# Will this change to a Trainium2 kernel pass its check?

The kernel runs 3 model parts in a row (eva02, sana, gemma270) on the 8 cores of one Trainium2 chip. It is written with Tile and Bass and kept as a source tree under src/, which a build step joins into one file. The check builds it, runs it in the instruction-level simulator with the race detector on, and compares the outputs with a reference. The source before the change passes.

## The change

~~~diff
--- a/src/eva02/layer.py
+++ b/src/eva02/layer.py
@@ -72,7 +72,7 @@
     rope.combine(m, L, "k", 1, 4, act)
     norm_in.turn_weight_parts(m, L, "v", 7, act)
     m.preload("Exp")
-def rest(m, L, cols, rows, with_half, beside_norm):
+def rest(m, L, cols, rows, with_half, beside_norm, at_end):
     clear_old(m, L)
     marks = project.project(m, L)
     project.moments(m, L, marks)
@@ -84,14 +84,16 @@
     L.zh_at, L.zhT_at = {}, {}
     hidden.normalize(m, L, 1)
     ffn.begin_down(m, rows, 2)
-    beside_norm()
+    back = beside_norm()
     warm.keep(m, 6, 3, L.half_at[1])
     hidden.turned(m, L, 1, cols, (4, 5, 6), (m.act, m.dve, m.act))
+    back()
     hidden.normalize(m, L, 0)
     own_turned = lambda half: half == 0 and hidden.turned(m, L, 0, cols, (7, 4, 5), (m.act, m.dve, m.act))
     marks = ffn.down(m, L, 1, 0, own_turned)
     part_at = pair.send_sums(m, "part", L.part_peer, L.part, C.SPANS, marks, 0)
     m.stream.hold("s_q0", part_at)
     marks = ffn.down(m, L, 0, 2)
+    at_end()
     L.y_at = pair.finish(m, L.x1, L.part_peer, part_at, L.y, C.SPANS, marks, 2, with_half)
 
--- a/src/eva02/project.py
+++ b/src/eva02/project.py
@@ -10,7 +10,6 @@
         a, b = half * 512, half * 512 + 512
         dense.begin(m, half, 512, rows.row("eva02_b_o", a, b), (0, m.const["eye"], L.own[:, a:b]))
     beside()
-    warm.keep(m, 6, 6)
 def project(m, L):
     marks = []
     views = [m.stream.use(f"e_o{i}") for i in range(3)]
--- a/src/gemma270/cache.py
+++ b/src/gemma270/cache.py
@@ -1,11 +1,13 @@
 from src.common import turn
 from src.gemma270 import config as C
 GROUPS = [(b, t, min(t + 4, C.TILES)) for b in range(C.SEQS) for t in range(0, C.TILES, 4)]
-def turn_keys(m, L, group, bank, lane):
+def turn_keys(m, L, group, bank):
     b, t0, t1 = GROUPS[group]
     sources = [L.k[:, b, t, f, :] for t in range(t0, t1) for f in range(2)]
     done = turn.blocks(m, bank, sources, [L.kv_at["k", b]])
     src = m.psum.half_words(bank, len(sources) * 128)
     dst = L.k[:, b, t0:t1, :, :].rearrange("p t f e -> p (t f e)")
-    L.keys_at = getattr(L, "keys_at", []) + [turn.out_plain(m, lane, dst, src, bank, done)]
+    def back(lane):
+        L.keys_at = getattr(L, "keys_at", []) + [turn.out_plain(m, lane, dst, src, bank, done)]
+    return back
 
--- a/src/sana/layer.py
+++ b/src/sana/layer.py
@@ -1,26 +1,31 @@
 from src.common import pair, warm
 from src.sana import config as C, ffn, mix, norm_in, project, qkv
-def to_norm(m, L, cols, rows, beside_norm, beside_state):
+def to_shares(m, L, cols, rows, beside_norm):
     L.m1.close(C.EPS)
-    qkv.begin(m, rows)
+    qkv.begin(m, rows, ("k", 2), ("v", 0))
     beside_norm()
-    warm.keep(m, 7, 2, L.m1.joined)
+    warm.keep(m, 5, 4)
     norm_in.turned(m, L, cols)
     m.dve.mark(m.nc.vector.memset(L.part, 0.0))
     qkv.keys(m, L, rows)
     qkv.values(m, L, rows)
     qkv.state(m, L)
-    got = mix.trade(m, L)
-    mix.total(m, L, got)
+    L.shares_at = mix.trade(m, L)
+def from_shares(m, L, cols, rows, beside_state, beside_norm):
+    mix.total(m, L, L.shares_at)
     qkv.queries(m, L, cols)
     beside_state()
-    warm.keep(m, 7, 6)
     project.begin(m, L, rows, 0, 1)
     mix.shares(m, L, lambda: project.begin(m, L, rows, 2))
     ffn.clear_old(m, L)
     project.project(m, L)
-def from_norm(m, L, cols, rows):
+    back = beside_norm()
+    warm.keep(m, 1, 3)
+    project.close(m, L)
+    warm.keep(m, 1, 2, L.m2.joined)
     project.turned(m, L, cols)
+    back()
+    m.stream.hold("s_down1", L.peer_at)
     ffn.up(m, L, cols)
     part_at = pair.send_sums(m, "s_part", L.part_peer, L.sent, C.SPANS, ffn.down(m, L, rows, 1, 4), 4)
     L.y_at = pair.finish(m, L.x1, L.part_peer, part_at, L.y, C.SPANS, ffn.down(m, L, rows, 0, 0), 0)
--- a/src/sana/project.py
+++ b/src/sana/project.py
@@ -1,5 +1,5 @@
 from concourse import mybir
-from src.common import dense, turn, warm
+from src.common import dense, turn
 from src.common.norm import Moments
 from src.sana import config as C
 OP = mybir.AluOpType
@@ -20,9 +20,8 @@
         m.act.wait(L.m2.piece(c, m.psum.bank(bank, C.CHUNK), done))
         L.x1_at.append(m.act.mark(m.nc.scalar.copy(L.x1[:, a:b], m.psum.bank(bank, C.CHUNK))))
         m.bank_free(L.x1_at[-1], bank)
-    warm.keep(m, 1, 4)
+def close(m, L):
     L.m2.close(C.EPS)
-    warm.keep(m, 1, 2, L.m2.joined)
 def turned(m, L, cols):
     m.act.wait(cols.ready)
     m.dve.wait(cols.ready, *L.x1_at)
--- a/src/sana/qkv.py
+++ b/src/sana/qkv.py
@@ -7,8 +7,8 @@
 OPEN = [("k", 0), ("k", 1), ("k", 2), ("v", 0)]
 def term(rows, n, c):
     return rows.row(f"sana_b_{n}", c * C.CHUNK, (c + 1) * C.CHUNK)
-def begin(m, rows):
-    for n, c in OPEN:
+def begin(m, rows, *which):
+    for n, c in which:
         dense.begin(m, BANKS[n] + c, C.CHUNK, term(rows, n, c))
 def chunk(m, L, rows, n, c):
     w = m.stream.use(f"s_{n}{c}")
--- a/src/schedule.py
+++ b/src/schedule.py
@@ -1,5 +1,5 @@
 from concourse import mybir
-from src.common import consts, order
+from src.common import consts, order, warm
 from src.common.arena import Shelf
 from src.common.exchange import Exchange
 from src.common.machine import Machine
@@ -8,7 +8,7 @@
 from src.eva02.plan import Plan as EvaPlan, loads as eva_loads
 from src.gemma270 import cache, layer as gemma, tables as gemma_tables
 from src.gemma270.plan import Plan as GemmaPlan, cols as gemma_cols, load_cache, loads as gemma_loads
-from src.sana import layer as sana, norm_in
+from src.sana import layer as sana, norm_in, qkv as sana_qkv
 from src.sana.plan import Plan as SanaPlan, loads as sana_loads
 EVA_COLS = [("eva02_g_m", 8), ("eva02_b_m", 8), ("eva02_g_hid", 11), ("eva02_b_hid", 11), ("eva02_b_q", 1), ("eva02_b_k", 1), ("eva02_b_v", 1)]
 SANA_COLS = [("sana_g_a", 9), ("sana_b_a", 9), ("sana_g_m", 9), ("sana_b_m", 9), ("sana_b_q", 9), ("sana_b_mup", 12)]
@@ -59,35 +59,39 @@
         load_cache(m, G, "k", E.early_free)
         load_cache(m, G, "v", [], [0])
         m.sp.wait(hello)
-        turn_keys = lambda groups, banks, lane=m.act: [cache.turn_keys(m, G, n, bank, lane) for n, bank in zip(groups, banks)]
-        project.trade(m, E, rows, lambda: turn_keys((0, 1, 2, 3), (2, 3, 4, 5), m.dve))
+        def turn_keys(groups, banks, *lanes):
+            back = [cache.turn_keys(m, G, n, bank) for n, bank in zip(groups, banks)]
+            return lambda: [write(lane) for write, lane in zip(back, lanes)]
+        project.trade(m, E, rows, lambda: turn_keys((0, 1), (2, 3), m.dve, m.act)())
+        scols.turn(4)
+        gcols.turn(5)
         m.sp.wait(E.recv_at)
         m.stream.issue(upto="e_down3")
-        scols.turn(3)
-        gcols.turn(4)
-        eva02.rest(m, E, cols, rows, lambda half, mark: norm_in.moments(m, S, half, mark), lambda: turn_keys([4], [7]))
+        with_half = lambda half, mark: norm_in.moments(m, S, half, mark)
+        at_end = lambda: (sana_qkv.begin(m, rows, ("k", 0), ("k", 1)), warm.keep(m, 6, 3))
+        eva02.rest(m, E, cols, rows, with_half, lambda: turn_keys([2], [7], m.act), at_end)
         load_cache(m, G, "v", [E.own_free], [1])
         m.stream.issue(upto="s_up0")
-    with m.section("sana"):
+    with m.section("sana_shares"):
         m.preload("Gelu_apprx_tanh")
         there = []
         def beside_norm():
             there.append(m.exchange.to_first("y0", y0_all, E.y, E.y_at))
-            turn_keys((5, 6), (6, 7))
-        def beside_state():
-            turn_keys((7, 8, 9), (4, 5, 3), m.dve)
-            gemma_tables.build(m, G, gcols)
-        sana.to_norm(m, S, scols, rows, beside_norm, beside_state)
-        m.stream.issue()
+            turn_keys((3, 4), (6, 7), m.act, m.act)()
+        sana.to_shares(m, S, scols, rows, beside_norm)
     with tc.manual_schedule(engines={mybir.EngineType.SP}):
-        last_sections(m, E, S, G, scols, rows, outs, there, y0_all, y1_all)
-def last_sections(m, E, S, G, scols, rows, outs, there, y0_all, y1_all):
+        last_sections(m, E, S, G, scols, gcols, rows, turn_keys, outs, there, y0_all, y1_all)
+def last_sections(m, E, S, G, scols, gcols, rows, turn_keys, outs, there, y0_all, y1_all):
     nc, wait = m.nc, m.exchange
     with m.section("y0_there"):
         wait.await_at_first(there[0], y0_all)
+        wait.pass_after(wait.sent["shares"], y0_all)
     store(nc, m.pid, outs[0], y0_all, E.y)
-    with m.section("sana_ffn"):
-        sana.from_norm(m, S, scols, rows)
+    with m.section("sana_state"):
+        beside_state = lambda: gemma_tables.build(m, G, gcols)
+        sana.from_shares(m, S, scols, rows, beside_state, lambda: turn_keys([5], [7], m.act))
+        m.stream.issue()
+        turn_keys((6, 7, 8, 9), (3, 7, 4, 5), m.act, m.dve, m.act, m.dve)()
     with m.section("gemma270_scores"):
         m.preload("Exp")
         there.append(wait.to_first("y1", y1_all, S.y, S.y_at))
~~~

## Review

The change splits the sana section, moves key turning and reorders waits. This look asks how src/schedule.py orders the sections, streams and exchanges before the change.

~~~text
$ cat -n src/schedule.py | sed -n '1,80p'
1	from concourse import mybir
2	from src.common import consts, order
3	from src.common.arena import Shelf
4	from src.common.exchange import Exchange
5	from src.common.machine import Machine
6	from src.common.stream import Stream
7	from src.eva02 import attend, layer as eva02, project, tokens
8	from src.eva02.plan import Plan as EvaPlan, loads as eva_loads
9	from src.gemma270 import cache, layer as gemma, tables as gemma_tables
10	from src.gemma270.plan import Plan as GemmaPlan, cols as gemma_cols, load_cache, loads as gemma_loads
11	from src.sana import layer as sana, norm_in
12	from src.sana.plan import Plan as SanaPlan, loads as sana_loads
13	EVA_COLS = [("eva02_g_m", 8), ("eva02_b_m", 8), ("eva02_g_hid", 11), ("eva02_b_hid", 11), ("eva02_b_q", 1), ("eva02_b_k", 1), ("eva02_b_v", 1)]
14	SANA_COLS = [("sana_g_a", 9), ("sana_b_a", 9), ("sana_g_m", 9), ("sana_b_m", 9), ("sana_b_q", 9), ("sana_b_mup", 12)]
15	ROWS = [("eva02_b_gate", 0, 0), ("sana_b_o", 0, 1344), ("eva02_b_up", 32, 0), ("sana_b_mdown", 32, 1344)]
16	ROWS += [("sana_b_k", 64, 0), ("sana_b_v", 64, 1152), ("eva02_b_o", 96, 0), ("eva02_b_down", 96, 1024)]
17	def store(nc, pid, out, sent, own, a=0, b=128):
18	    if a == 0:
19	        nc.sync.dma_start(out=order.blocks(out[:, :])[0], in_=own)
20	    target = out[:, :].rearrange("(p s) d -> p s d", s=8)
21	    source = sent.rearrange("(s p) d -> p s d", s=8)
22	    nc.sync.dma_start(out=target[a:b, 1:8], in_=source[a:b, 1:8], cond=pid == 0)
23	def program(tc, ins, outs):
24	    nc = tc.nc
25	    y0_all = nc.dram_tensor("y0_all", [1024, 1024], outs[0].dtype)[:, :]
26	    y1_all = nc.dram_tensor("y1_all", [1024, 1152], outs[0].dtype)[:, :]
27	    m = Machine(tc, ins)
28	    m.stream, m.exchange = Stream(m), Exchange(m)
29	    m.stream.plan(eva_loads(ins) + sana_loads(ins) + gemma_loads(ins))
30	    E = EvaPlan(m)
31	    S = SanaPlan(m, E.y)
32	    G = GemmaPlan(m, S.y)
33	    shelf = Shelf(m.sbuf, "c", "const")
34	    consts.place(m, shelf)
35	    cols = consts.Columns(m, shelf, "e", EVA_COLS)
36	    scols = consts.Columns(m, shelf, "s", SANA_COLS)
37	    gcols = consts.Columns(m, shelf, "g", gemma_cols())
38	    rows = consts.Rows(m, shelf, 2496)
39	    strided = consts.Strided(m, shelf, "eva02_g_a", "eva02_b_a")
40	    with m.section("eva02"):
41	        consts.load(m, m.act)
42	        tokens.load_all(m, E, lambda: strided.load(m.sp))
43	        consts.build(m)
44	        for x in (cols, scols, gcols):
45	            x.clear()
46	        cols.load(m.sp)
47	        eva02.begin(m, E)
48	        eva02.fill(m, E)
49	        rows.clear()
50	        eva02.projections(m, E, cols, strided)
51	        hello = m.exchange.hello(E.arm_at["k", 1])
52	        attend.run(m, E)
53	        m.preload("Silu")
54	        small = [lambda: rows.load(m.sp, ROWS), lambda: scols.load(m.sp), lambda: gcols.load(m.sp), lambda: tokens.load_own(m, E)]
55	        for load, upto in zip(small, ("e_gate0", "e_up0", "e_gate1", "e_up1")):
56	            m.stream.issue(upto=upto)
57	            load()
58	        m.stream.issue(upto="e_up2")
59	        load_cache(m, G, "k", E.early_free)
60	        load_cache(m, G, "v", [], [0])
61	        m.sp.wait(hello)
62	        turn_keys = lambda groups, banks, lane=m.act: [cache.turn_keys(m, G, n, bank, lane) for n, bank in zip(groups, banks)]
63	        project.trade(m, E, rows, lambda: turn_keys((0, 1, 2, 3), (2, 3, 4, 5), m.dve))
64	        m.sp.wait(E.recv_at)
65	        m.stream.issue(upto="e_down3")
66	        scols.turn(3)
67	        gcols.turn(4)
68	        eva02.rest(m, E, cols, rows, lambda half, mark: norm_in.moments(m, S, half, mark), lambda: turn_keys([4], [7]))
69	        load_cache(m, G, "v", [E.own_free], [1])
70	        m.stream.issue(upto="s_up0")
71	    with m.section("sana"):
72	        m.preload("Gelu_apprx_tanh")
73	        there = []
74	        def beside_norm():
75	            there.append(m.exchange.to_first("y0", y0_all, E.y, E.y_at))
76	            turn_keys((5, 6), (6, 7))
77	        def beside_state():
78	            turn_keys((7, 8, 9), (4, 5, 3), m.dve)
79	            gemma_tables.build(m, G, gcols)
80	        sana.to_norm(m, S, scols, rows, beside_norm, beside_state)
~~~

The printed lines gave the section order. This look asks how lanes, marks, waits, sections and bank frees are built in src/common/machine.py.

~~~text
$ cat -n src/common/machine.py | sed -n '1,80p'
1	from contextlib import contextmanager
2	from concourse import mybir
3	from src.common import arena
4	class Lane:
5	    def __init__(self, tc, engine, name):
6	        self.e = engine
7	        self.sem = tc.alloc_semaphore(f"{name}_count")
8	        self.n, self.seen, self.section = 0, {}, None
9	    def enter(self, section):
10	        self.n, self.section = 0, section
11	        self.seen = {k: v for k, v in self.seen.items() if k[1] is None}
12	    def mark(self, inst):
13	        inst.then_inc(self.sem, 1)
14	        self.n += 1
15	        return (self.sem, self.n, self.section)
16	    @property
17	    def so_far(self):
18	        return (self.sem, self.n, self.section)
19	    def wait(self, *marks):
20	        for m in marks:
21	            if isinstance(m, list):
22	                self.wait(*m)
23	            elif m is not None and m[2] in (None, self.section):
24	                sem, value, section = m
25	                key = (id(sem), section)
26	                if self.seen.get(key, 0) < value:
27	                    self.e.wait_ge(sem, value)
28	                    self.seen[key] = value
29	class Batch:
30	    def __init__(self, tc, name):
31	        self.sem = tc.alloc_semaphore(name)
32	        self.n = 0
33	    def add(self, lane, out, in_):
34	        lane.e.dma_start(out=out, in_=in_).then_inc(self.sem, 16)
35	        self.n += 16
36	    @property
37	    def all(self):
38	        return (self.sem, self.n, None)
39	class Machine:
40	    def __init__(self, tc, ins):
41	        nc = tc.nc
42	        self.tc, self.nc, self.ins = tc, nc, ins
43	        self.pe = Lane(tc, nc.tensor, "pe")
44	        self.act = Lane(tc, nc.scalar, "act")
45	        self.dve = Lane(tc, nc.vector, "dve")
46	        self.pool = Lane(tc, nc.gpsimd, "pool")
47	        self.sp = Lane(tc, nc.sync, "sp")
48	        self.lanes = (self.pe, self.act, self.dve, self.pool, self.sp)
49	        self.sbuf = arena.Sbuf(nc)
50	        self.psum = arena.Psum(nc)
51	        self.const = {}
52	        self.stream = None
53	        self.exchange = None
54	    @contextmanager
55	    def section(self, name):
56	        done = {}
57	        for lane in self.lanes:
58	            lane.enter(name)
59	        self.psum.free = [None] * 8
60	        before = {i.name for i in self.nc.all_instructions()}
61	        with self.tc.tile_critical(name=name, done=done):
62	            self.also, self.named = {}, []
63	            yield self
64	            body = [i for i in self.nc.all_instructions() if i.name not in before]
65	            mine = [*self.sbuf.touched(body), self.psum.t[:], *self.named]
66	            for lane in self.lanes[:4]:
67	                if lane.n:
68	                    done[(lane.sem, lane.n)] = mine
69	            for (sem, value, _), tensors in self.also.items():
70	                done[(sem, value)] = tensors
71	    def preload(self, function):
72	        self.nc.scalar.preload_act_table(getattr(mybir.ActivationFunctionType, function))
73	    def bank_wait(self, bank):
74	        self.pe.wait(self.psum.free[bank])
75	    def bank_free(self, mark, *banks):
76	        for b in banks:
77	            self.psum.free[b] = mark
~~~

The printed lines showed that the stream has hold and issue. This look asks how src/common/stream.py decides slots, holds and issue order, since the change adds a hold on s_down1.

~~~text
$ cat -n src/common/stream.py | sed -n '1,75p'
1	from src.common import arena
2	from src.common.arena import BF16
3	def ktiles(w, a, b, rows=None):
4	    lo, hi = rows or (0, w.shape[0])
5	    return w[lo:hi, a:b].rearrange("(k p) n -> p k n", p=128)
6	class Load:
7	    def __init__(self, name, parts):
8	        self.name, self.parts = name, parts
9	        self.ready = self.freed = self.slot = None
10	        self.after = ()
11	class Stream:
12	    def __init__(self, m):
13	        self.m = m
14	        ring = m.sbuf.place("ring", [128, arena.SLOTS, arena.SLOT_BYTES // 2], BF16, "ring", 0)
15	        self.slots = [ring[:, i, :] for i in range(arena.SLOTS)]
16	        self.sems = [m.tc.alloc_semaphore(f"slot{i}") for i in range(arena.SLOTS)]
17	        self.level = [0] * arena.SLOTS
18	        self.loads, self.issued, self.by_name = [], 0, {}
19	    def plan(self, loads):
20	        for load in loads:
21	            i = len(self.loads)
22	            load.slot = i % arena.SLOTS
23	            self.level[load.slot] += 16 * len(load.parts)
24	            load.ready = (self.sems[load.slot], self.level[load.slot], None)
25	            self.loads.append(load)
26	            self.by_name[load.name] = load
27	    def view(self, load, part):
28	        at, shape, _ = load.parts[part]
29	        n = 1
30	        for d in shape[1:]:
31	            n *= d
32	        flat = self.slots[load.slot][0 : shape[0], at : at + n]
33	        return flat if len(shape) == 2 else flat.rearrange("p (a b) -> p a b", b=shape[2])
34	    def use(self, name, part=0):
35	        load = self.by_name[name]
36	        self.m.pe.wait(load.ready)
37	        return self.view(load, part)
38	    def use_all(self, name, n):
39	        load = self.by_name[name]
40	        self.m.pe.wait(load.ready)
41	        tiles = sum(shape[1] for _, shape, _ in load.parts)
42	        return self.slots[load.slot][:, 0 : tiles * n].rearrange("p (k n) -> p k n", n=n)
43	    def done(self, name, mark):
44	        self.by_name[name].freed = mark
45	    def hold(self, name, *marks):
46	        self.by_name[name].after = marks
47	    def issue(self, upto=None):
48	        lane = self.m.sp
49	        while self.issued < len(self.loads):
50	            i = self.issued
51	            load = self.loads[i]
52	            if i >= arena.SLOTS:
53	                lane.wait(self.loads[i - arena.SLOTS].freed)
54	            lane.wait(*load.after)
55	            for part, (_, _, source) in enumerate(load.parts):
56	                lane.e.dma_start(out=self.view(load, part), in_=source).then_inc(self.sems[load.slot], 16)
57	            self.issued += 1
58	            if load.name == upto:
59	                return
~~~

The lines showed that Lane.wait drops marks of other sections and that each section resets psum.free. Hazards: the k0 and k1 banks across sections, late turned keys, SP order. This look asks which banks src/sana/qkv.py uses.

~~~text
$ cat -n src/sana/qkv.py | sed -n '1,70p'
1	from concourse import mybir
2	from src.common import dense
3	from src.sana import config as C
4	ACT = mybir.ActivationFunctionType
5	OP = mybir.AluOpType
6	BANKS = {"k": 0, "v": 3}
7	OPEN = [("k", 0), ("k", 1), ("k", 2), ("v", 0)]
8	def term(rows, n, c):
9	    return rows.row(f"sana_b_{n}", c * C.CHUNK, (c + 1) * C.CHUNK)
10	def begin(m, rows):
11	    for n, c in OPEN:
12	        dense.begin(m, BANKS[n] + c, C.CHUNK, term(rows, n, c))
13	def chunk(m, L, rows, n, c):
14	    w = m.stream.use(f"s_{n}{c}")
15	    bias = None if (n, c) in OPEN else term(rows, n, c)
16	    done = dense.group(m, BANKS[n] + c, C.CHUNK, lambda k: L.hT[:, k, :], lambda k: w[:, k, :], range(C.KT), bias, lambda k: L.hT_at[k], first=bias is not None)
17	    m.stream.done(f"s_{n}{c}", done)
18	    return done
19	def keys(m, L, rows):
20	    for c in range(C.CHUNKS):
21	        m.act.wait(chunk(m, L, rows, "k", c))
22	        mark = m.act.mark(m.nc.scalar.activation(L.k[:, c * C.CHUNK : (c + 1) * C.CHUNK], m.psum.bank(c, C.CHUNK), ACT.Relu, bias=m.const["zero"][:, 0:1]))
23	        m.bank_free(mark, c)
24	    L.k_at = mark
25	def values(m, L, rows):
26	    m.dve.mark(m.nc.vector.memset(L.v[:, :, C.HEAD : C.WITH_SUM], 1.0))
27	    for c in range(C.CHUNKS):
28	        m.dve.wait(chunk(m, L, rows, "v", c))
29	        src = m.psum.bank(3 + c, C.CHUNK).rearrange("p (h e) -> p h e", e=C.HEAD)
30	        mark = m.dve.mark(m.nc.vector.tensor_copy(L.v[:, c * 12 : (c + 1) * 12, 0 : C.HEAD], src))
31	        m.bank_free(mark, 3 + c)
32	    L.v_at = mark
33	def state(m, L):
34	    m.pe.wait(L.k_at, L.v_at)
35	    m.bank_wait(6)
36	    for h in range(C.HEADS):
37	        g, j = divmod(h, 4)
38	        out = m.psum.bank(6)[32 * j : 32 * j + 32, g * C.WITH_SUM : (g + 1) * C.WITH_SUM]
39	        inst = m.nc.tensor.matmul(out, L.k[:, h * 32 : h * 32 + 32], L.v[:, h, :], start=True, stop=True)
40	    m.dve.wait(m.pe.mark(inst))
41	    L.part_at = m.dve.mark(m.nc.vector.tensor_copy(L.part[:, 0 : C.STATE], m.psum.bank(6, C.STATE)))
42	    m.bank_free(L.part_at, 6)
43	def queries(m, L, cols):
44	    L.qT_at = []
45	    for c in range(C.CHUNKS):
46	        w = m.stream.use(f"s_q{c}")
47	        done = dense.turned(m, c, lambda k, t: w[:, k, t * 128 : (t + 1) * 128], lambda k: L.hT[:, k, :], range(3), range(C.KT))
48	        m.stream.done(f"s_q{c}", done)
49	        m.act.wait(done, cols.ready)
50	        for t in range(3):
51	            src = m.psum.bank(c)[:, t * 128 : (t + 1) * 128]
52	            mark = m.act.mark(m.nc.scalar.activation(L.qT[:, c * 3 + t, :], src, ACT.Relu, bias=cols.col("sana_b_q", c * 3 + t), scale=1.0))
53	        m.bank_free(mark, c)
54	        L.qT_at.append(mark)
~~~

The bank helpers live in src/common. This look asks for the whole text of turn, which decides who waits for a bank and who frees it.

~~~text
$ grep -rnE '^.+$' src/common/turn.py
1:from concourse import mybir
2:OP = mybir.AluOpType
3:ACT = mybir.ActivationFunctionType
4:def blocks(m, bank, sources, after=()):
5:    m.pe.wait(m.const["eye_at"], *after)
6:    m.bank_wait(bank)
7:    out = m.psum.half_words(bank)
8:    for i, src in enumerate(sources):
9:        n = src.shape[1]
10:        inst = m.nc.tensor.transpose(out[0:n, i * 128 : i * 128 + src.shape[0]], src, m.const["eye"][0 : src.shape[0], 0 : src.shape[0]])
11:    return m.pe.mark(inst)
12:def out_scaled(m, lane, bank, pieces, after):
13:    lane.wait(after)
14:    marks = []
15:    for at, dst, scale, bias, *rows in pieces:
16:        src = m.psum.half_words(bank)[rows[0] if rows else slice(0, 128), at : at + dst.shape[1]]
17:        if lane is m.act:
18:            inst = m.nc.scalar.activation(dst, src, ACT.Identity, bias=bias, scale=scale)
19:        else:
20:            inst = m.nc.vector.tensor_scalar(dst, src, scale, bias, OP.mult, OP.add)
21:        marks.append(lane.mark(inst))
22:    m.bank_free(marks[-1], bank)
23:    return marks
24:def out_plain(m, lane, dst, src, bank, after):
25:    lane.wait(after)
26:    inst = m.nc.scalar.copy(dst, src) if lane is m.act else m.nc.vector.tensor_copy(dst, src)
27:    mark = lane.mark(inst)
28:    m.bank_free(mark, bank)
29:    return mark
30:def normalized(m, moments, x, z, out, pieces, scale, bias, again=()):
31:    marks, done = {}, []
32:    for ks, _, _ in pieces:
33:        cols = slice(ks[0] * 128, ks[-1] * 128 + 128)
34:        done.append(moments.rows(z[:, cols], x[:, cols]))
35:    for (ks, bank, lane), ready in zip(pieces, done):
36:        turned = blocks(m, bank, [z[:, k * 128 : (k + 1) * 128] for k in ks], [ready])
37:        places = [(i, k) for i, k in enumerate(ks)] + [(ks.index(b), k) for b, k in again if b in ks]
38:        got = out_scaled(m, lane, bank, [(i * 128, out[:, k, :], scale(k), bias(k)) for i, k in places], turned)
39:        marks |= {k: mark for (_, k), mark in zip(places, got)}
40:    return [marks[k] for k in sorted(marks)]
~~~

The lines showed that send_sums and finish come from src/common/pair.py. This look asks which banks, lanes and marks these two use.

~~~text
$ cat -n src/common/pair.py | sed -n '1,60p'
1	from concourse import mybir
2	OP = mybir.AluOpType
3	def send_sums(m, name, box, tile, spans, marks, base):
4	    sent = []
5	    for i, (a, b) in enumerate(spans):
6	        lane = (m.act, m.dve)[i % 2]
7	        lane.wait(marks[i])
8	        copy = m.nc.scalar.copy if lane is m.act else m.nc.vector.tensor_copy
9	        sent.append(lane.mark(copy(tile[:, a:b], m.psum.bank(base + i, b - a))))
10	        m.bank_free(sent[-1], base + i)
11	    return m.exchange.to_peer(name, box, tile, sent)
12	def finish(m, x, box, box_at, y, spans, marks, base, with_span=lambda i, mark: None):
13	    v, out = m.nc.vector, []
14	    m.dve.wait(box_at)
15	    m.dve.wait(m.dve.mark(v.tensor_tensor(x, x, box, OP.add)))
16	    for i, (a, b) in enumerate(spans):
17	        m.dve.wait(marks[i])
18	        out.append(m.dve.mark(v.tensor_tensor(y[:, a:b], m.psum.bank(base + i, b - a), x[:, a:b], OP.add)))
19	        m.bank_free(out[-1], base + i)
20	        with_span(i, out[-1])
21	    return out
~~~

This look asks for every line in src/ that holds a matmul, transpose, bank_wait or bank_free, dense.begin and warm.keep among them.

~~~text
$ grep -rnE 'matmul|transpose\(|bank_wait|bank_free|psum\.free' src
src/sana/mix.py:9:    with m.nc.allow_low_precision("the sum is fp32, the result is a matmul operand"):
src/sana/mix.py:18:        m.bank_wait(j)
src/sana/mix.py:22:            inst[j] = t.matmul(m.psum.bank(j)[:, at], L.qT[rows, g, :], L.state[rows, at], start=True, stop=True)
src/sana/mix.py:36:    m.bank_free(mark, 0, 1, 2, 3)
src/sana/project.py:22:        m.bank_free(L.x1_at[-1], bank)
src/sana/ffn.py:28:            m.bank_free(L.hidT_at[g][k], bank)
src/sana/qkv.py:23:        m.bank_free(mark, c)
src/sana/qkv.py:31:        m.bank_free(mark, 3 + c)
src/sana/qkv.py:35:    m.bank_wait(6)
src/sana/qkv.py:39:        inst = m.nc.tensor.matmul(out, L.k[:, h * 32 : h * 32 + 32], L.v[:, h, :], start=True, stop=True)
src/sana/qkv.py:42:    m.bank_free(L.part_at, 6)
src/sana/qkv.py:53:        m.bank_free(mark, c)
src/common/turn.py:6:    m.bank_wait(bank)
src/common/turn.py:10:        inst = m.nc.tensor.transpose(out[0:n, i * 128 : i * 128 + src.shape[0]], src, m.const["eye"][0 : src.shape[0], 0 : src.shape[0]])
src/common/turn.py:22:    m.bank_free(marks[-1], bank)
src/common/turn.py:28:    m.bank_free(mark, bank)
src/common/warm.py:3:    m.bank_wait(bank)
src/common/warm.py:5:        inst = m.nc.tensor.matmul(m.psum.bank(bank), m.const["hot"][:, 0, :], m.const["spare_row"], start=True, stop=True)
src/common/warm.py:6:    m.bank_free(m.pe.mark(inst), bank)
src/common/machine.py:59:        self.psum.free = [None] * 8
src/common/machine.py:73:    def bank_wait(self, bank):
src/common/machine.py:74:        self.pe.wait(self.psum.free[bank])
src/common/machine.py:75:    def bank_free(self, mark, *banks):
src/common/machine.py:77:            self.psum.free[b] = mark
src/common/consts.py:87:        m.bank_wait(bank)
src/common/consts.py:89:        done = m.pe.mark(m.nc.tensor.transpose(out, self.raw[0 : self.total, :], m.const["eye"][0 : self.total, 0 : self.total]))
src/common/consts.py:92:        m.bank_free(self.ready, bank)
src/common/dense.py:5:        m.bank_wait(bank)
src/common/dense.py:8:        inst = t.matmul(out, lhs(k), rhs(k), start=first and i == 0, stop=last and bias is None and i == len(tiles) - 1, skip_group_check=not first)
src/common/dense.py:11:        inst = t.matmul(out, hot, row, start=False, stop=last)
src/common/dense.py:14:    m.bank_wait(bank)
src/common/dense.py:16:    m.nc.tensor.matmul(m.psum.bank(bank, cols), hot, row, start=True, stop=False, skip_group_check=True)
src/common/dense.py:18:        m.nc.tensor.matmul(m.psum.bank(bank)[:, at : at + rhs.shape[1]], lhs, rhs, start=False, stop=False, skip_group_check=True)
src/common/dense.py:20:    m.bank_wait(bank)
src/common/dense.py:26:            inst = m.nc.tensor.matmul(out, w, rhs(k), start=j == 0, stop=j == len(ks) - 1)
src/common/pair.py:10:        m.bank_free(sent[-1], base + i)
src/common/pair.py:19:        m.bank_free(out[-1], base + i)
src/gemma270/project.py:9:    m.bank_wait(2)
src/gemma270/project.py:13:            inst = t.matmul(m.psum.bank(2)[:, 2 * j : 2 * j + 2], w[:, j * 128 : (j + 1) * 128], L.mix[:, k, :], start=k == 0, stop=k == 7)
src/gemma270/project.py:21:    m.bank_free([done, gained], 2)
(129 lines in all)
~~~

The lines showed that turn.blocks does not free the bank, while out_scaled and out_plain do. This look asks which banks project.begin, project.project and project.turned in sana use while group 5 sits in bank 7.

~~~text
$ cat -n src/sana/project.py | sed -n '1,45p'
1	from concourse import mybir
2	from src.common import dense, turn, warm
3	from src.common.norm import Moments
4	from src.sana import config as C
5	OP = mybir.AluOpType
6	BANKS = (6, 7, 0)
7	def begin(m, L, rows, *chunks):
8	    for c in chunks:
9	        a, b = c * C.CHUNK, (c + 1) * C.CHUNK
10	        spans = [(lo, hi) for lo, hi in ((a, min(b, C.Y_WIDTH)), (C.Y_WIDTH, b)) if lo < hi]
11	        y = [(lo - a, m.const["eye"], L.y0[:, lo % C.Y_WIDTH : lo % C.Y_WIDTH + hi - lo]) for lo, hi in spans]
12	        dense.begin(m, BANKS[c], C.CHUNK, rows.row("sana_b_o", a, b), *y)
13	def project(m, L):
14	    L.m2, L.x1_at = Moments(m, L.shelf, "s_m2", C.CHUNKS), []
15	    for c, bank in enumerate(BANKS):
16	        w = m.stream.use(f"s_o{c}")
17	        a, b = c * C.CHUNK, (c + 1) * C.CHUNK
18	        done = dense.group(m, bank, C.CHUNK, lambda k: L.mixT[:, k, :], lambda k: w[:, k, :], range(C.KT), None, lambda k: L.mixT_at[k], first=False)
19	        m.stream.done(f"s_o{c}", done)
20	        m.act.wait(L.m2.piece(c, m.psum.bank(bank, C.CHUNK), done))
21	        L.x1_at.append(m.act.mark(m.nc.scalar.copy(L.x1[:, a:b], m.psum.bank(bank, C.CHUNK))))
22	        m.bank_free(L.x1_at[-1], bank)
23	    warm.keep(m, 1, 4)
24	    L.m2.close(C.EPS)
25	    warm.keep(m, 1, 2, L.m2.joined)
26	def turned(m, L, cols):
27	    m.act.wait(cols.ready)
28	    m.dve.wait(cols.ready, *L.x1_at)
29	    pieces = [((0, 1, 2), 4, m.act), ((3, 4, 5), 5, m.dve), ((6, 7, 8), 6, m.act)]
30	    L.h2T_at = turn.normalized(m, L.m2, L.x1, L.z, L.hT, pieces, lambda k: cols.col("sana_g_m", k), lambda k: cols.col("sana_b_m", k))
31	    L.peer_at = m.exchange.to_peer("s_hT", L.hT_peer, L.hT, [L.h2T_at[5], L.h2T_at[8]])
~~~

project.begin opens banks 6, 7, 0; turned uses 4, 5, 6, so during turned bank 7 holds group 5 alone. The section split makes the offsets of sana tiles matter. This look asks for the whole of src/sana/plan.py: which tiles share bytes, and the order of the loads.

~~~text
$ grep -rnE '^.+$' src/sana/plan.py
1:from src.common.arena import BF16, FP32, Shelf, region_start
2:from src.common.stream import Load, ktiles
3:from src.sana import config as C
4:Y0_AT = 27904
5:class Plan:
6:    def __init__(self, m, y0):
7:        self.y0 = y0
8:        assert y0.tensor.manual_sbuf_range[0] == region_start("work") + Y0_AT
9:        w = Shelf(m.sbuf, "s", "work")
10:        self.z = w.put("z", [128, C.D], BF16)
11:        self.hT = w.put("hT", [128, C.KT, 128], BF16)
12:        self.x1 = w.put("x1", [128, C.D], FP32)
13:        self.mix = w.put("mix", [128, C.D], BF16)
14:        self.mixT = w.put("mixT", [128, C.KT, 128], BF16)
15:        self.part = w.put("part", [128, 8 * C.SHARE], FP32)
16:        self.total = w.put("total", [128, C.SHARE], BF16)
17:        self.den = w.put("den", [128, 4, C.GROUPS], FP32)
18:        self.shelf = w
19:        mark = w.at + 1024
20:        w2 = Shelf(m.sbuf, "s", "work", mark)
21:        self.k = w2.put("k", [128, C.D], BF16)
22:        self.v = w2.put("v", [128, C.HEADS, C.WITH_SUM], BF16)
23:        self.qT = w2.put("qT", [128, C.KT, 128], BF16)
24:        assert w2.at <= Y0_AT, w2.at
25:        w3 = Shelf(m.sbuf, "s", "work", mark)
26:        self.hidT = w3.put("hidT", [128, 2, C.HID_KT, 128], BF16)
27:        self.y = w3.put("y", [128, C.D], BF16)
28:        self.sent = w3.put("sent", [128, C.D], BF16)
29:        assert w3.at <= Y0_AT, w3.at
30:        self.hT_peer = m.exchange.box("s_hT_peer", [128, C.KT, 128], BF16)
31:        self.part_peer = m.exchange.box("s_part_peer", [128, C.D], BF16)
32:        self.shares = m.exchange.box("s_shares", [128, 8, C.SHARE], FP32)
33:        self.state = m.exchange.box("s_state", [128, 8 * C.SHARE], BF16)
34:def loads(ins):
35:    w = {k: ins["sana_w_" + k] for k in ("q", "k", "v", "o", "mup", "mdown")}
36:    out = []
37:    for n in "kvqo":
38:        for c in range(C.CHUNKS):
39:            out.append(Load(f"s_{n}{c}", [(0, [128, C.KT, C.CHUNK], ktiles(w[n], c * C.CHUNK, (c + 1) * C.CHUNK))]))
40:    for c, (a, b) in enumerate(C.UP):
(46 lines in all)
~~~

The lines on bank 7 closed the late group 5 copy. This look asks what eva02 rest does in full around the new at_end, and in which banks its hidden steps stay open.

~~~text
$ cat -n src/eva02/layer.py | sed -n '62,99p'
62	    rope.tables(m, L, 1, (2, 0), (act, act))
63	    qkv.project(m, L, "q", 2, 3)
64	    qkv.correct(m, L, "q", 0)
65	    qkv.correct(m, L, "k", 1)
66	    rope.products(m, L, "q", 0, 1)
67	    norm_in.weight_sums(m, L, "v", strided, 7)
68	    rope.combine(m, L, "k", 0, 3, act)
69	    rope.products(m, L, "k", 1, 2)
70	    norm_in.weight_parts(m, L, "v", cols, 7)
71	    rope.combine(m, L, "q", 0, 5, act)
72	    rope.combine(m, L, "k", 1, 4, act)
73	    norm_in.turn_weight_parts(m, L, "v", 7, act)
74	    m.preload("Exp")
75	def rest(m, L, cols, rows, with_half, beside_norm):
76	    clear_old(m, L)
77	    marks = project.project(m, L)
78	    project.moments(m, L, marks)
79	    ffn.begin(m, L, rows, 0, 1)
80	    m.pe.wait(L.mo.joined)
81	    ffn.begin(m, L, rows, 2)
82	    project.turn_own(m, L, cols)
83	    ffn.gate_up(m, L, rows)
84	    L.zh_at, L.zhT_at = {}, {}
85	    hidden.normalize(m, L, 1)
86	    ffn.begin_down(m, rows, 2)
87	    beside_norm()
88	    warm.keep(m, 6, 3, L.half_at[1])
89	    hidden.turned(m, L, 1, cols, (4, 5, 6), (m.act, m.dve, m.act))
90	    hidden.normalize(m, L, 0)
91	    own_turned = lambda half: half == 0 and hidden.turned(m, L, 0, cols, (7, 4, 5), (m.act, m.dve, m.act))
92	    marks = ffn.down(m, L, 1, 0, own_turned)
93	    part_at = pair.send_sums(m, "part", L.part_peer, L.part, C.SPANS, marks, 0)
94	    m.stream.hold("s_q0", part_at)
95	    marks = ffn.down(m, L, 0, 2)
96	    L.y_at = pair.finish(m, L.x1, L.part_peer, part_at, L.y, C.SPANS, marks, 2, with_half)
~~~

Eva02 leaves banks 0 and 1 free before at_end, with frees from send_sums. The printed lines showed that Machine.section uses tc.tile_critical with a done dictionary. This look asks what docs/ says on done, on waiting at entry, and on cleared counts.

~~~text
$ grep -rnE 'done=|`done`|tile_critical|keepalive_nop|clobber_nop|manual_schedule' docs
(library or docs, not printed)
~~~

The grep pointed to lines 118 to 180 of docs/trainium-docs/programming-models/02-tile.md. This look asks how counts at entry, waits across sections and left-out accesses behave with done.

~~~text
$ cat -n docs/trainium-docs/programming-models/02-tile.md | sed -n '136,184p'
(library or docs, not printed)
~~~

The page showed that, with done=, Tile orders each body instruction behind what came before on the tensors that it accesses, that the entry count of a listed semaphore is added to the wait_ge calls of the body, and that a tile listed under several keys counts as finished once every key is reached. The page lines closed the cleared-count question. Does the changed kernel pass?

## Verdict

1. The change splits sana at the shares exchange, opens sana banks 0 and 1 in eva02, delays key copies, and issues the last loads after the y0 store.
2. Banks 0 and 1: send_sums (pair.py 10) frees them before at_end; dense.begin waits, finish reads 2 and 3. The closing keep marks PE, so the eva02 count covers the open matmuls.
3. Late copies: blocks leaves the free mark to out_plain. Group 2 sits in bank 7 while eva02 turns half 1 in 4, 5, 6; half 0 takes 7 after back(). Group 5 takes bank 7 after x1_at frees it; keep uses 1, sana turned uses 4, 5, 6.
4. Marks dropped across the split (k and v frees, hT, part): the Tile page says that with done= Tile orders a body instruction behind what came before on the tensors that it accesses, and that at the edges of a body, tensors which alloc_sbuf_tensor_at put on shared bytes under different names are ordered as if they overlapped; section() lists touched tensors and PSUM. The entry count of a listed semaphore is added to the wait_ge calls of the body, so the SP waits on PE stay valid.
5. SP order: the k, v, q and o loads precede s_up0 and are issued in eva02. The y0 and shares waits need no later load. s_down1 waits for peer_at, which needs s_o, no later load. No cycle was found.
6. Open but light: hidden.py, norm.py and the alias handling of build.py were not read; they likely hold. The heaviest risk, bank 7, comes out safe.

Forecast: passes.

## The check

~~~text
tile_stack_eva02_sana_gemma270.py: 43 modules, 2022 lines
Relative error of output 0 in the simulator: 4.547e-03
Relative error of output 1 in the simulator: 4.138e-03
Relative error of output 2 in the simulator: 5.430e-03
1 passed
~~~

## What the pass rests on

The check passed, with output errors between 4.138e-03 and 5.430e-03, so the forecast held. Banks 0 and 1 are now opened for sana while eva02 still runs. Does the order of at_end after pair.send_sums carry that, when moving at_end ahead of send_sums is the whole edit?

at_end calls dense.begin on banks 0 and 1, which hold the eva02 down sums of half 1. Behind send_sums, psum.free holds the ACT and DVE copy marks of these banks, so PE waits for the copy out of each bank before the start matmul on that bank. Ahead of send_sums, psum.free does not yet hold these marks, and PE overwrites the sums while ACT and DVE copy them into L.part. Nothing else orders PE behind these copies, so the race detector should report a RaceCondition on PSUM.

~~~diff
--- a/src/eva02/layer.py
+++ b/src/eva02/layer.py
@@ -91,9 +91,9 @@
     hidden.normalize(m, L, 0)
     own_turned = lambda half: half == 0 and hidden.turned(m, L, 0, cols, (7, 4, 5), (m.act, m.dve, m.act))
     marks = ffn.down(m, L, 1, 0, own_turned)
+    at_end()
     part_at = pair.send_sums(m, "part", L.part_peer, L.part, C.SPANS, marks, 0)
     m.stream.hold("s_q0", part_at)
     marks = ffn.down(m, L, 0, 2)
-    at_end()
     L.y_at = pair.finish(m, L.x1, L.part_peer, part_at, L.y, C.SPANS, marks, 2, with_half)
 
~~~

Data race: the race detector should stop the run with a RaceCondition between a PE matmul write to PSUM bank 0 or 1 and the ACT or DVE copy of send_sums that reads the same bank.

~~~text
tile_stack_eva02_sana_gemma270.py: 43 modules, 2022 lines
E   concourse.bass_interp.WorkerRaceCondition: Worker process crashed during simulation: 1 (exit code 1), 2 (exit code 1), 3 (exit code 1), 4 (exit code 1), 5 (exit code 1), 6 (exit code 1), 7 (exit code 1), 8 (exit code 1)
E   Worker 1 raised bass_rust.PsumBankConflict: PSUM bank conflict (core 0): PE WRITE(banks) and the earlier Activation READ(banks) both use PSUM bank 0, partitions 0-31, and nothing orders them: the earlier instruction is Activation instruction #84 and engine PE is only synchronized with Activation instructions through #76. Two engines may not access one 2048-byte PSUM bank within the same 32-partition quadrant at the same time, reads included and whether or not their bytes overlap (here partitions 0-127 on Activation and 0-127 on PE): the bank is one single-ported RAM per partition and the hardware does not arbitrate. On trn2 the NEFF runs to completion and NRT reports TRAINIUM_NC_ERROR_TYPE_PSUM_COLLISION (NRT_EXEC_COMPLETED_WITH_ERR, code 1004), a colliding read can return corrupted data and a colliding Activation or DVE write is mostly dropped; measured for every pairing of a PE write, an Activation read or write and a DVE read or write in one block, clean across quadrants and across banks. Order the two with a semaphore wait, or put them on different banks. (neuron-cc's schedul
E   Prior Instruction I-2668 : ACT TensorCopy out=[dt.bfloat16@timed_kernel/f_part_131_set:[[1024, 128], [1, 512]]] in=[dt.float32@banks_set:[[4096, 128], [1, 512]]]  update:S[act_count]++1 layer=timed_kernel
E   Current Instruction I-2663 :  PE Matmult out=[dt.float32@banks_set:[[4096, 128], [1, 384]]] in=[dt.bfloat16@timed_kernel/c_rows_212_set:[[2496, 128], [1, 384]], dt.bfloat16@timed_kernel/c_hot_205_set+256:[[512, 128], [1, 128]]] start_tensor_calc=True stop_tensor_calc=False tile_size=(128, 128) tile_position=(0, 0)  layer=timed_kernel
E   Prior READ AP: PhysicalAccessPattern(ap=[[4096, 128], [1, 512]], offset=0, dtype=dt.float32, dynamic_ap_info=None, memref='banks', memsetref='banks_set', shape_register=None, bass_ap=None)
E   Current WRITE AP: PhysicalAccessPattern(ap=[[4096, 128], [1, 384]], offset=0, dtype=dt.float32, dynamic_ap_info=None, memref='banks', memsetref='banks_set', shape_register=None, bass_ap=None)
E   Prior Instruction Traceback:
E     File "test_sim_stack_eva02_sana_gemma270.py", line 1161, in test_tile_stack_eva02_sana_gemma270
E       _rtest()
E     File "test_sim_stack_eva02_sana_gemma270.py", line 867, in test_tile_stack_eva02_sana_gemma270
E       _ret = tile_stack_eva02_sana_gemma270_kernel(tc, ins, outs)
E     File "src/main.py:12, in tile_stack_eva02_sana_gemma270_kernel
E       schedule__program(tc, ins, outs)
E     File "src/schedule.py:72, in schedule__program
E       eva02_layer__rest(m, E, cols, rows, with_half, lambda: turn_keys([2], [7], m.act), at_end)
E     File "src/eva02/layer.py:95, in eva02_layer__rest
E       part_at = common_pair__send_sums(m, "part", L.part_peer, L.part, eva02_config__SPANS, marks, 0)
E     File "src/common/pair.py:9, in common_pair__send_sums
E       sent.append(lane.mark(copy(tile[:, a:b], m.psum.bank(base + i, b - a))))
E   Current Instruction Traceback:
E     File "test_sim_stack_eva02_sana_gemma270.py", line 1161, in test_tile_stack_eva02_sana_gemma270
E       _rtest()
E     File "test_sim_stack_eva02_sana_gemma270.py", line 867, in test_tile_stack_eva02_sana_gemma270
E       _ret = tile_stack_eva02_sana_gemma270_kernel(tc, ins, outs)
E     File "src/main.py:12, in tile_stack_eva02_sana_gemma270_kernel
E       schedule__program(tc, ins, outs)
E     File "src/schedule.py:72, in schedule__program
E       eva02_layer__rest(m, E, cols, rows, with_half, lambda: turn_keys([2], [7], m.act), at_end)
E     File "src/eva02/layer.py:94, in eva02_layer__rest
E       at_end()
E     File "src/schedule.py:71, in <lambda>
E       at_end = lambda: (sana_qkv__begin(m, rows, ("k", 0), ("k", 1)), common_warm__keep(m, 6, 3))
E     File "src/sana/qkv.py:12, in sana_qkv__begin
E       common_dense__begin(m, sana_qkv__BANKS[n] + c, sana_config__CHUNK, sana_qkv__term(rows, n, c))
E     File "src/common/dense.py:16, in common_dense__begin
E       m.nc.tensor.matmul(m.psum.bank(bank, cols), hot, row, start=True, stop=False, skip_group_check=True)
E   (The other workers' errors are in this exception's `raised`, and on stderr.)
1 failed
~~~

## Why

In src/eva02/layer.py the passing version calls at_end after pair.send_sums. By then bank_free (pair.py 10) has put the marks of the ACT and DVE copies into psum.free, and dense.begin calls bank_wait, so PE waits for a bank's copy before it opens that bank for sana. With at_end moved ahead of send_sums, and so ahead of the second ffn.down too, the run failed: PsumBankConflict names the PE write of dense.py 16 and Activation copy #84 of pair.py 9 on bank 0, with PE synchronized only through #76. This bears out the order for bank 0; bank 1, the late key copies and the section split were not isolated.

To carry away: the kernel passed where the matmul that opens bank 0 for sana came after send_sums' copy in the program, and failed where it came before.

Read before the verdict: src/schedule.py:1-80, src/common/machine.py:1-80, src/common/stream.py:1-75, src/sana/qkv.py:1-70, src/common/pair.py:1-60, src/sana/project.py:1-45, src/eva02/layer.py:62-99, docs/trainium-docs/programming-models/02-tile.md:136-184.
